# Will this change to a Trainium2 kernel pass its check?

The kernel runs 3 model parts in a row (loftr, citri, dsdec) on the 8 cores of one Trainium2 chip. It is written with Tile and Bass and kept as a source tree under src/, which a build step joins into one file. The check builds it, runs it in the instruction-level simulator with the race detector on, and compares the outputs with a reference. The source before the change passes.

## The change

~~~diff
--- a/src/citri/plan.py
+++ b/src/citri/plan.py
@@ -7,6 +7,6 @@
     "ident gb2 h3p hidp psend wup wdown wgate wupg wuk wukT lat0 lat1 lat2 latT "
 )
 DOWN = (
-    "ident y0o vc2 hid2 precv wdown yT ysum ysb wsq lat3 lat4 lat5 latT "
+    "ones5 ident y0o vc2 hid2 precv wdown yT ysum ysb wsq lat3 lat4 lat5 latT "
 )
 
--- a/src/common/arena.py
+++ b/src/common/arena.py
@@ -35,7 +35,7 @@
     ("qn", [128, 2, 48], BF), ("qr", [64, 2, 48], BF), ("qs", [128, 8, 10, 6], BF), ("qall", [128, 8, 10, 6], BF), ("qpad", [128, 5, 6, 32], BF),
     ("kvs", [48, 72], BF), ("kvall", [6, 8, 72], BF), ("latn", [6, 576], BF), ("lsq", [6, 4], F32), ("krt", [64, 6], BF),
     ("P", [96, 2, 513], BF), ("smx", [96, 2, 8], F32), ("PT", [128, 2, 4, 96], BF), ("pn", [96, 2, 6], BF), ("PTn", [6, 2, 96], BF), ("ctxT", [128, 4, 96], BF),
-    ("y2T", [128, 16, 48], BF), ("y2r", [48, 2048], BF), ("rotT", [64, 6, 513], BF),
+    ("y2T", [128, 16, 48], BF), *((f"y2r{q}", [48, 512], BF) for q in range(4)), ("rotT", [64, 6, 513], BF),
 ]
 PSEND = [("psend", [128, 8, 128], BF)]
 ACT3B = [
@@ -90,6 +90,7 @@
         for name, (offset, shape, dtype) in spots.items():
             setattr(self, name, nc.alloc_sbuf_tensor_at(name, shape, dtype, offset=offset))
         self.lat, self.wuv = [getattr(self, f"lat{b}") for b in range(6)], [getattr(self, f"wuv{b}") for b in range(4)]
+        self.y2r = [getattr(self, f"y2r{q}") for q in range(4)]
         self.bank = [nc.alloc_psum_tensor(f"bank{i}", [128, 512], F32) for i in range(BANKS)]
     def pick(self, names, banks):
         return [getattr(self, n)[:] for n in names.split()] + [self.bank[int(b)][:] for b in banks]
--- a/src/common/kernel.py
+++ b/src/common/kernel.py
@@ -7,7 +7,7 @@
 RING = 8
 SMALL = "gains taps citri dsdec edge x0 x1 loftr keys values issued latent"
 SECTIONS = "state dense pair down gate attend project mlp final"
-MARKS = "state gate kvs qs mixs os hid3 pair y0 rows0 y0r h3 parts rows1 y1"
+MARKS = "state gate kvs qs mixs os hid3 pair y0 rows0 y0r h3 parts rows1 y1 out0 out1 out2 out3"
 ROWS = "y0 y1 fs"
 class Kernel:
     def __init__(self, tc, ins, outs):
--- a/src/dsdec/final.py
+++ b/src/dsdec/final.py
@@ -14,14 +14,14 @@
     nc.vector.wait_ge(k.dve, n.dve)
     nc.vector.tensor_tensor(a.y2T[:, 0:2, :], a.fs[:].rearrange("p (i t) -> p i t", i=2), a.xn[:, 0:2, :], OP.add).then_inc(k.dve, 1)
     nc.vector.wait_ge(k.far.fs, arrivals(1))
-    for h, at in ((0, 2), (1, 8)):
-        end = 8 * h + 8
+    for q in range(4):
+        at, end = max(4 * q, 2), 4 * q + 4
         nc.vector.tensor_tensor(a.y2T[:, at:end, :], o[:, at:end, :], a.xn[:, at:end, :], OP.add).then_inc(k.dve, 1)
-    for h in range(2):
-        nc.tensor.wait_ge(k.dve, n.dve + h + 2)
-        transposes.turn(k, h, ((a.y2T[:, 8 * h + b, :], b * 128) for b in range(8))).then_inc(k.pe, 1)
-    for h, (engine, copy, sem) in enumerate(((nc.scalar, nc.scalar.copy, k.act), (nc.vector, nc.vector.tensor_copy, k.dve))):
-        engine.wait_ge(k.pe, n.pe + h + 1)
-        copy(a.y2r[:, h * 1024:h * 1024 + 1024], a.bf(h)[0:48, :]).then_inc(sem, 1)
-    return n._replace(pe=n.pe + 2, act=n.act + 1, dve=n.dve + 4)
+    for q in range(4):
+        nc.tensor.wait_ge(k.dve, n.dve + q + 2)
+        transposes.turn(k, q, ((a.y2T[:, 4 * q + b, :], b * 128) for b in range(4))).then_inc(k.pe, 1)
+        engine, copy = ((nc.scalar, nc.scalar.copy), (nc.vector, nc.vector.tensor_copy))[q % 2]
+        engine.wait_ge(k.pe, n.pe + q + 1)
+        copy(a.y2r[q][:], a.bf(q)[0:48, 0:512]).then_inc(getattr(k.mark, f"out{q}"), 1)
+    return n._replace(pe=n.pe + 4, dve=n.dve + 5)
 
--- a/src/dsdec/plan.py
+++ b/src/dsdec/plan.py
@@ -3,16 +3,16 @@
     "ident ones5 eps e2r sq sqb vc2 gl wex yT y0o y1T y1r x3f x3 x3q xg vc3 r3 r3c ones10 wq3 wkv qn qr turn wukT rot rotT wgate "
 )
 ATTEND = (
-    "ident eps qall qpad kvall latn lsq gc krt turn latT rotT P smx PT whose pn PTn lat0 lat1 lat2 lat3 lat4 lat5 ctxT wuv0 wuv1 wuv2 "
+    "ones5 ident eps qall qpad kvall latn lsq gc krt turn latT rotT P smx PT whose pn PTn lat0 lat1 lat2 lat3 lat4 lat5 ctxT wuv0 wuv1 wuv2 "
     "wuv3 wo3 wupg fall "
 )
 PROJECT = (
-    "wo3 mixall "
+    "ones5 wo3 mixall "
 )
 MLP = (
-    "oall x3 xn xnq vc3 xg2 ones11 eps r4 wgate wupg wdown3 gt ut tt "
+    "ones5 oall x3 xn xnq vc3 xg2 ones11 eps r4 wgate wupg wdown3 gt ut tt "
 )
 FINAL = (
-    "hidall wdown3 fall fs xn y2T y2r ident "
+    "ones5 hidall wdown3 fall fs xn y2T ident "
 )
 
--- a/src/schedule.py
+++ b/src/schedule.py
@@ -96,6 +96,7 @@
         n = down.own(k, n)
         n = gate.squeeze(k, n, k.mark.gate)
         n = cache.latents(k, n, 3, ((3, 4, 0), (5, 6, 0), (1, 2, 0)))
+        consts.warm(k, 7, 16)
         close(k, n, "down")
     return n
 def third(k, n):
@@ -105,7 +106,7 @@
         stream.run(k, plan3.WGATE, load3.third(k))
         n = gate.excite(k, n)
         n = o = out2.own(k, n)
-        consts.warm(k, 0, 16)
+        consts.warm(k, 0, 22)
         n = gate.forward(k, n)
         n = query3.norm(k, n)
         n = q = query3.project(k, n, k.mark.kvs)
@@ -145,6 +146,7 @@
             n = weights.turn(k, n, t, scaled[t])
         n = context.context(k, n)
         n = context.mix(k, n, k.mark.mixs)
+        consts.warm(k, 3, 24)
         close(k, n, "attend")
     return n
 def run(k):
@@ -164,8 +166,9 @@
     k.tc.no_sync_barrier()
     n = fourth(k, n)
     oproj3.gather_mix(k)
-    with section(k, "project", "4", plan3.PROJECT, ("os", 1, k.a.os[:])):
+    with section(k, "project", "34", plan3.PROJECT, ("os", 1, k.a.os[:])):
         n = oproj3.oproj(k, n, k.mark.os)
+        consts.warm(k, 3, 32)
         close(k, n, "project")
     oproj3.gather_o(k)
     stream.release(k)
@@ -174,17 +177,20 @@
         stream.run(k, plan3.WDOWN, load3.sixth(k))
         n = mlp3.norm(k, n)
         n = mlp3.gate(k, n, k.mark.hid3)
+        consts.warm(k, 5, 24)
         close(k, n, "mlp")
     with solo(k, "y1", k.y1[:, :], k.a.y1r[:]):
         rows.keep(k, out2.places(k, k.y1), k.own.y1)
         rows.landed(k, k.y1, k.far.y1, 2, (k.own.y1, 32), k.mark.y1)
     sent = mlp3.gather_hidden(k)
     rows.store(k, k.y1, k.outs[1], sent)
-    with section(k, "final", "014", plan3.FINAL):
+    with section(k, "final", "01234", plan3.FINAL, *((f"out{q}", 1, k.a.y2r[q][:]) for q in range(4))):
         n = d = down3.down(k, n)
         final.send(k, d)
         k.nc.gpsimd.wait_ge(k.sent.pair, 48)
+        consts.warm(k, 1, 30)
         n = final.total(k, n)
         close(k, n, "final")
-    k.nc.scalar.dma_start(out=k.outs[2][:, :], in_=k.a.y2r[:])
+    for q in range(4):
+        (k.nc.sync if q % 2 else k.nc.scalar).dma_start(out=k.outs[2][:, q * 512:q * 512 + 512], in_=k.a.y2r[q][:])
 
~~~

## Review

The diff adds consts.warm calls with a bank and a count in five sections of src/schedule.py, raises the count of gate's existing call from 16 to 22, and adds ones5 to several section lists. Where is warm defined, which sections already call it, and who names ones5 in src/?

~~~text
$ grep -rnE 'warm\(|ones5' src
src/citri/norm.py:11:    consts.warm(k, 2, 8)
src/citri/norm.py:15:    consts.warm(k, 6, 24)
src/citri/norm.py:20:    consts.warm(k, 6, 18)
src/schedule.py:23:        consts.warm(k, 3, 60)
src/schedule.py:38:        consts.warm(k, 3, 24)
src/schedule.py:108:        consts.warm(k, 0, 16)
src/common/arena.py:14:    ("ident", [128, 128], BF), ("ones5", [128, 128], BF), ("ones10", [128, 128], BF), ("ones11", [128, 128], BF),
src/common/consts.py:8:    for t, v in ((a.ones5[:], 1 / 512), (a.brow[:], 0.0), (a.e0[:], 0.0)):
src/common/consts.py:21:def warm(k, bank, count):
src/common/consts.py:23:        k.nc.tensor.matmul(k.a.f32(bank)[:, 0:128], k.a.ones5[:], k.a.ones5[:], start=True, stop=True)
src/loftr/norm.py:42:    consts.warm(k, 3, 12)
src/loftr/norm.py:44:    consts.warm(k, 3, 14)
src/loftr/mlp.py:14:    consts.warm(k, 1, 6)
src/loftr/mlp.py:17:    n = norms.mean(k, n, a.ones5[:], 7, NP, [a.x1b[:, b, :] for b in range(4)], a.mu1[:])
src/loftr/mlp.py:18:    consts.warm(k, 1, 16)
src/loftr/mlp.py:21:    n = norms.deviation(k, n, a.ones5[:], 0, NP, [(a.c1q[:, b, :], n.act - 1 + b // 2) for b in range(4)], a.eps[:, 0:1], a.rs2[:])
src/loftr/mlp.py:22:    consts.warm(k, 1, 16)
src/loftr/plan.py:3:    "ident ones5 ones10 ones11 e0 eps edge x vr1 vr1b brow vc1 xh st1 mv1 rs1 hT neg ek kk vv qT sn sd wk wv wq wo vr2 vr2b vc2 gl vr3 "
src/loftr/plan.py:7:    "ident e0 eps edge sall sn sd qT neg mixT x brow wo x1b ones5 mu1 c1 c1q rs2 h2 gb1 vc1 wmup hid1 wmdown y0c y0o "
src/dsdec/plan.py:3:    "ident ones5 eps e2r sq sqb vc2 gl wex yT y0o y1T y1r x3f x3 x3q xg vc3 r3 r3c ones10 wq3 wkv qn qr turn wukT rot rotT wgate "
~~~

The grep showed warm at src/common/consts.py:21-23, a matmul of ones5 by ones5 into columns 0:128 of a bank, and calls in schedule.py lines 23, 38 and 108 before the change. What does schedule.py do around each added call, and which banks does each section hold?

~~~text
$ cat -n src/schedule.py | sed -n '80,159p'
80	        k.nc.gpsimd.nop().then_inc(k.mark.rows0, 1)
81	    k.tc.no_sync_barrier()
82	    with section(k, "pair", "01234567", plan2.PAIR):
83	        n = vectors.pads(k, n)
84	        n = cache.keys(k, n, 4)
85	        n = cache.latents(k, n, 0, ((5, 6, 0), (7, 4, 0), (5, 6, 2)))
86	        n = up.run(k, n, False)
87	        n = down.partial(k, n)
88	        close(k, n, "pair")
89	    k.tc.no_sync_barrier()
90	    pair.parts(k, n)
91	    with solo(k, "y0", k.y0[:, :], k.a.y0r[:]):
92	        rows.keep(k, out.places(k, k.y0), k.own.y0)
93	        rows.landed(k, k.y0, k.far.y0, 3, (k.own.y0, 48), k.mark.y0)
94	    rows.store(k, k.y0, k.outs[0])
95	    with section(k, "down", "01234567", plan2.DOWN, ("gate", 3, a.e2s[:])):
96	        n = down.own(k, n)
97	        n = gate.squeeze(k, n, k.mark.gate)
98	        n = cache.latents(k, n, 3, ((3, 4, 0), (5, 6, 0), (1, 2, 0)))
99	        close(k, n, "down")
100	    return n
101	def third(k, n):
102	    a = k.a
103	    with section(k, "gate", "01234567", plan3.GATE, ("kvs", 1, a.kvs[:]), ("qs", 2, a.qs[:])):
104	        stream.behind(k, 2)
105	        stream.run(k, plan3.WGATE, load3.third(k))
106	        n = gate.excite(k, n)
107	        n = o = out2.own(k, n)
108	        consts.warm(k, 0, 16)
109	        n = gate.forward(k, n)
110	        n = query3.norm(k, n)
111	        n = q = query3.project(k, n, k.mark.kvs)
112	        n = query3.absorb(k, n, k.mark.qs)
113	        for sem, value in ((k.act, q.act), (k.dve, q.dve), (k.mark.qs, 2)):
114	            k.nc.tensor.wait_ge(sem, value)
115	        n = d = out2.rest(k, n)
116	        n = cache.rotary(k, n, (7, 3, 4))
117	        n = out2.turn(k, n, o.pool, d.dve)
118	        close(k, n, "gate")
119	    return n
120	def fourth(k, n):
121	    with section(k, "attend", "01234567", plan3.ATTEND, ("mixs", 1, k.a.mixs[:])):
122	        stream.behind(k, 3)
123	        stream.run(k, plan3.WUV, load3.fourth(k))
124	        n = p = scores.pack(k, n)
125	        n = final.blank(k, n)
126	        k.nc.tensor.wait_ge(k.act, p.act)
127	        k.nc.tensor.wait_ge(k.dve, p.dve)
128	        n = a = scores.scores(k, n, 0, 1)
129	        n = b = scores.scores(k, n, 1, 1)
130	        n = latent.run(k, n)
131	        k.nc.tensor.wait_ge(k.dve, n.dve)
132	        n = c = scores.scores(k, n, 0, 0)
133	        n = d = scores.scores(k, n, 1, 0)
134	        shifted = []
135	        for t, counts in enumerate(((a.pe, c.pe), (b.pe, d.pe))):
136	            n = weights.shift(k, n, t, counts)
137	            shifted.append(n.dve)
138	        scaled = []
139	        for t in range(2):
140	            n = w = weights.powers(k, n, t, shifted[t])
141	            n = weights.divide(k, n, t, w.act)
142	            n = weights.new(k, n, t)
143	            scaled.append(n.dve)
144	        for t in range(2):
145	            n = weights.turn(k, n, t, scaled[t])
146	        n = context.context(k, n)
147	        n = context.mix(k, n, k.mark.mixs)
148	        close(k, n, "attend")
149	    return n
150	def run(k):
151	    n = first(k)
152	    state.gather(k)
153	    stream.release(k)
154	    n = second(k, n)
155	    n = half(k, n)
156	    gate.gather(k)
157	    stream.release(k)
158	    n = third(k, n)
159	    query3.scatter(k)
~~~

The lines show the existing warm on bank 0 and the sections, each ended by close, but not the tail with project, mlp and final. Splitting y2r in src/common/arena.py might move bytes, and ones5 may lie under reused space. Where do the arena lists place ones5, y2r, rotT and the later-section tiles?

~~~text
$ cat -n src/common/arena.py | sed -n '10,89p'
10	        out[name] = (base, shape, dtype)
11	        base += -(-size // 32) * 32
12	    return out, base
13	CONST = [
14	    ("ident", [128, 128], BF), ("ones5", [128, 128], BF), ("ones10", [128, 128], BF), ("ones11", [128, 128], BF),
15	    ("e0", [128, 182], BF), ("edge", [128, 4], F32), ("eps", [128, 2], F32), ("brow", [128, 4, 512], BF),
16	    ("vr1", [8, 128], BF), ("vr1b", [20, 128], BF), ("vc1", [128, 28], F32), ("vr2", [88, 128], BF), ("vr2b", [57, 128], BF), ("vc2", [128, 145], F32),
17	    ("vr3", [32, 128], BF), ("vc3", [128, 32], F32), ("turn", [64, 64], BF), ("gc", [6, 512], BF), ("whose", [96, 2, 6], BF), ("cs", [64, 2], F32), ("csb", [64, 2], BF),
18	]
19	ACT1 = [
20	    ("x", [128, 2, 512], BF), ("xh", [128, 2, 512], BF), ("st1", [128, 2, 6], F32), ("mv1", [128, 2, 2], F32), ("rs1", [128, 2], F32),
21	    ("hT", [128, 4, 182], BF), ("neg", [128, 2, 512], F32), ("ek", [128, 2, 512], BF), ("kk", [128, 2, 512], BF), ("vv", [128, 2, 4, 129], BF),
22	    ("ssend", [128, 4, 65], BF), ("sall", [128, 8, 260], BF), ("sn", [128, 4, 128], BF), ("sd", [128, 4, 128], BF),
23	    ("qT", [128, 4, 182], BF), ("mixT", [128, 4, 182], BF), ("x1b", [128, 4, 182], BF), ("c1", [128, 4, 182], BF), ("c1q", [128, 4, 182], BF),
24	    ("mu1", [128, 182], F32), ("rs2", [128, 182], F32), ("h2", [128, 4, 183], BF), ("gb1", [128, 8], F32), ("hid1", [128, 8, 182], BF),
25	]
26	KEEP = [("y0c", [128, 4, 182], BF), ("y0o", [128, 4, 160], BF), ("y0r", [128, 2, 512], BF)]
27	ACT2 = [
28	    ("ub", [128, 8, 128], BF), ("c2", [128, 8, 128], BF), ("c2q", [128, 8, 128], BF), ("mu2", [128, 128], F32), ("rs3", [128, 128], F32), ("h3", [128, 8, 129], BF), ("gb2", [128, 8], F32), ("h3p", [128, 8, 129], BF),
29	    ("hid2", [128, 8, 128], BF), ("hidp", [128, 8, 128], BF), ("precv", [128, 8, 128], BF), ("yT", [128, 8, 128], BF), ("ysum", [128, 8], F32), ("ysb", [128, 8], BF),
30	    ("e2s", [128, 73], BF), ("e2r", [128, 8, 73], BF), ("sq", [128, 4], F32), ("sqb", [128, 1], BF), ("gl", [128, 3, 8], F32),
31	    ("y1T", [128, 8, 128], BF), ("y1r", [128, 1024], BF),
32	]
33	ACT3 = [
34	    ("x3f", [128, 8, 48], F32), ("x3", [128, 8, 48], BF), ("x3q", [128, 8, 48], BF), ("xg", [128, 16, 48], BF), ("r3", [128, 48], F32), ("r3c", [48, 1], F32),
35	    ("qn", [128, 2, 48], BF), ("qr", [64, 2, 48], BF), ("qs", [128, 8, 10, 6], BF), ("qall", [128, 8, 10, 6], BF), ("qpad", [128, 5, 6, 32], BF),
36	    ("kvs", [48, 72], BF), ("kvall", [6, 8, 72], BF), ("latn", [6, 576], BF), ("lsq", [6, 4], F32), ("krt", [64, 6], BF),
37	    ("P", [96, 2, 513], BF), ("smx", [96, 2, 8], F32), ("PT", [128, 2, 4, 96], BF), ("pn", [96, 2, 6], BF), ("PTn", [6, 2, 96], BF), ("ctxT", [128, 4, 96], BF),
38	    ("y2T", [128, 16, 48], BF), ("y2r", [48, 2048], BF), ("rotT", [64, 6, 513], BF),
39	]
40	PSEND = [("psend", [128, 8, 128], BF)]
41	ACT3B = [
42	    ("mixs", [128, 16, 6], BF), ("mixall", [128, 8, 96], BF), ("os", [128, 2, 48], BF), ("oall", [128, 8, 96], BF),
43	    ("xn", [128, 16, 48], F32), ("xnq", [128, 16, 48], BF), ("xg2", [128, 16, 48], BF), ("r4", [128, 48], F32),
44	    ("gt", [128, 3, 48], F32), ("tt", [128, 3, 48], F32), ("ut", [128, 3, 48], F32), ("hid3", [128, 3, 48], BF), ("fs", [128, 96], BF),
45	]
46	W1 = [("wk", [128, 4, 512], BF), ("wv", [128, 4, 512], BF), ("wq", [128, 4, 512], BF), ("wo", [128, 4, 512], BF)]
47	W1B = [("wdown", [128, 8, 1024], BF)]
48	W1C = [("wo3", [128, 16, 256], BF), ("hidall", [128, 8, 144], BF), ("fall", [128, 8, 96], BF)]
49	W2 = [("wmup", [128, 4, 1024], BF), ("wmdown", [128, 8, 512], BF)]
50	W2B = [("wgate", [128, 16, 384], BF)]
51	W3 = [("wup", [128, 8, 1024], BF)]
52	W3B = [(f"wuv{b}", [128, 2048], BF) for b in range(4)]
53	W4 = [("wupg", [128, 16, 384], BF)]
54	DIAG = [("diag", [128, 8, 11, 128], BF)]
55	DIAGB = [("latT", [128, 6, 4, 513], BF)]
56	OWN = [("wq3", [128, 16, 384], BF), ("wsq", [128, 8, 128], BF), ("wex", [128, 1024], BF), *((f"lat{b}", [128, 4, 512], BF) for b in range(6)), ("rot", [128, 6, 4, 64], BF),
57	       ("wkv", [128, 16, 72], BF), ("wuk", [128, 4, 2, 128], BF), ("wukT", [128, 2, 512], BF)]
58	LATE = [("wdown3", [128, 24, 256], BF)]
59	def plan():
60	    spots, marks = {}, {}
61	    def put(mark, base, items, room=None):
62	        got, end = lay(base, *items)
63	        assert room is None or end <= base + room, (mark, end - base, room)
64	        spots.update(got)
65	        marks[mark] = end
66	        return end
67	    a = put("const", BASE, CONST)
68	    b = max(put("act1", a, ACT1), put("act3", a, ACT3))
69	    put("psend", a, PSEND)
70	    c = put("keep", b, KEEP)
71	    d = put("act2", c, ACT2)
72	    put("act3b", c, ACT3B, 12832)
73	    e = put("w1", d, W1)
74	    put("w1b", d, W1B, e - d)
75	    put("w1c", d, W1C, e - d)
76	    f = put("w2", e, W2)
77	    put("w2b", e, W2B, f - e)
78	    h = put("w3", f, W3)
79	    put("w3b", f, W3B, h - f)
80	    f = put("w4", h, W4)
81	    g = max(put("diag", f, DIAG), put("diagb", f, DIAGB))
82	    put("own", g, OWN)
83	    put("late", g, LATE, 12288)
84	    return spots, marks
85	class Arena:
86	    def __init__(self, nc):
87	        spots, marks = plan()
88	        0 and print({k: v - BASE for k, v in marks.items()}, "room", END - BASE)
89	        self.slab = nc.alloc_sbuf_tensor("slab", [128, (END - BASE) // 2 - 64], BF)
~~~

The lines place ones5 in CONST, which ends at a before the overlaid lists start; four 1024-byte parts fill the 4096 bytes y2r had, so rotT keeps its offset. Open hazards: each warm bank's last reader, mark out0 to out3 counts, final's added banks, queue order. What surrounds mlp and final, and which banks does mlp hold?

~~~text
$ cat -n src/schedule.py | sed -n '156,192p'
156	    gate.gather(k)
157	    stream.release(k)
158	    n = third(k, n)
159	    query3.scatter(k)
160	    stream.release(k)
161	    with solo(k, "rows1", k.y1[:, :], k.a.y1r[:]):
162	        rows.send(k, out2.places(k, k.y1), k.far.y1, k.sent.y1)
163	        k.nc.gpsimd.nop().then_inc(k.mark.rows1, 1)
164	    k.tc.no_sync_barrier()
165	    n = fourth(k, n)
166	    oproj3.gather_mix(k)
167	    with section(k, "project", "4", plan3.PROJECT, ("os", 1, k.a.os[:])):
168	        n = oproj3.oproj(k, n, k.mark.os)
169	        close(k, n, "project")
170	    oproj3.gather_o(k)
171	    stream.release(k)
172	    with section(k, "mlp", "235", plan3.MLP, ("hid3", 1, k.a.hid3[:])):
173	        stream.behind(k, 4)
174	        stream.run(k, plan3.WDOWN, load3.sixth(k))
175	        n = mlp3.norm(k, n)
176	        n = mlp3.gate(k, n, k.mark.hid3)
177	        close(k, n, "mlp")
178	    with solo(k, "y1", k.y1[:, :], k.a.y1r[:]):
179	        rows.keep(k, out2.places(k, k.y1), k.own.y1)
180	        rows.landed(k, k.y1, k.far.y1, 2, (k.own.y1, 32), k.mark.y1)
181	    sent = mlp3.gather_hidden(k)
182	    rows.store(k, k.y1, k.outs[1], sent)
183	    with section(k, "final", "014", plan3.FINAL):
184	        n = d = down3.down(k, n)
185	        final.send(k, d)
186	        k.nc.gpsimd.wait_ge(k.sent.pair, 48)
187	        n = final.total(k, n)
188	        close(k, n, "final")
189	    k.nc.scalar.dma_start(out=k.outs[2][:, :], in_=k.a.y2r[:])
~~~

The diff puts consts.warm on bank 5 straight after mlp3.gate in the mlp section, where mlp3 is likely src/dsdec/mlp.py beside the diff's src/dsdec/final.py. Which engine reads bank 5 there last, and does the tensor engine wait for that reader before it returns?

~~~text
$ cat -n src/dsdec/mlp.py | sed -n '1,50p'
1	from src.common import exchange, stream
2	from src.common.gemm import block, product
3	from src.common.ops import AF, OP, spread
4	from src.dsdec.config import VEC
5	from src.dsdec.plan import WGATE, WUP
6	def norm(k, n):
7	    nc, a = k.nc, k.a
8	    o = a.oall[:].rearrange("p r (i t) -> p (r i) t", i=2)
9	    half = (slice(0, 8), slice(8, 16))
10	    for h in half:
11	        nc.vector.tensor_tensor(a.xn[:, h, :], a.x3[:], o[:, h, :], OP.add).then_inc(k.dve, 1)
12	    for i, h in enumerate(half):
13	        nc.scalar.wait_ge(k.dve, n.dve + i + 1)
14	        nc.scalar.activation(out=a.xnq[:, h, :], in_=a.xn[:, h, :], func=AF.Square).then_inc(k.act, 1)
15	        g = a.vc3[:, VEC["g_m"] + 8 * i:VEC["g_m"] + 8 * i + 8]
16	        nc.vector.wait_ge(k.dve, n.dve + i + 1)
17	        nc.vector.tensor_tensor(a.xg2[:, h, :], a.xn[:, h, :], spread(g, 2, 48), OP.mult).then_inc(k.dve, 1)
18	    product(k, a.f32(5)[:, 0:48], ((a.ones11[:], a.xnq[:, b, :], *[(k.act, n.act + b // 8 + 1)] * (b % 8 == 0)) for b in range(16))).then_inc(k.pe, 1)
19	    nc.scalar.wait_ge(k.pe, n.pe + 1)
20	    nc.scalar.activation(out=a.r4[:], in_=a.f32(5)[:, 0:48], func=AF.Ln, bias=a.eps[:, 1:2]).then_inc(k.act, 1)
21	    nc.scalar.wait_ge(k.act, n.act + 3)
22	    nc.scalar.activation(out=a.r4[:], in_=a.r4[:], func=AF.Exp, scale=-0.5).then_inc(k.act, 1)
23	    nc.scalar.preload_act_table_set("exp_and_others")
24	    return n._replace(pe=n.pe + 1, act=n.act + 4, dve=n.dve + 4)
25	def gate(k, n, mark):
26	    nc, a = k.nc, k.a
27	    for w, load, bank in ((a.wgate, WGATE, 2), (a.wupg, WUP, 3)):
28	        stream.wait(nc.tensor, k, load)
29	        for o in range(3):
30	            ins = product(k, a.f32(bank)[:, o * 48:o * 48 + 48], ((block(w, i, o), a.xg2[:, i, :], *[(k.dve, n.dve - 1 + i // 8)] * (i % 8 == 0)) for i in range(16)))
31	        ins.then_inc(k.pe, 1)
32	    nc.vector.wait_ge(k.act, n.act)
33	    for i, (out, bank) in enumerate(((a.gt, 2), (a.ut, 3))):
34	        nc.vector.wait_ge(k.pe, n.pe + i + 1)
35	        nc.vector.tensor_tensor(out[:], a.f32(bank)[:, 0:144].rearrange("p (o t) -> p o t", o=3), spread(a.r4[:], 1, 3), OP.mult).then_inc(k.dve, 1)
36	    nc.scalar.wait_ge(k.dve, n.dve + 1)
37	    nc.scalar.activation(out=a.tt[:], in_=a.gt[:], func=AF.Tanh, scale=0.5).then_inc(k.act, 1)
38	    nc.vector.wait_ge(k.act, n.act + 1)
39	    nc.vector.scalar_tensor_tensor(a.tt[:], a.tt[:], 1.0, a.gt[:], OP.add, OP.mult).then_inc(k.dve, 1)
40	    nc.vector.wait_ge(k.dve, n.dve + 3)
41	    nc.vector.scalar_tensor_tensor(a.hid3[:], a.tt[:], 0.5, a.ut[:], OP.mult, OP.mult).then_inc(mark, 1)
42	    return n._replace(pe=n.pe + 2, act=n.act + 1, dve=n.dve + 3)
43	def gather_hidden(k):
44	    return exchange.broadcast(k.tc, (k.a.hidall[:], k.a.hid3[:].rearrange("p o t -> p (o t)"), exchange.GATHER))
~~~

In mlp.py norm, scalar's Ln at line 20 reads bank 5 columns 0:48; gate's tensor products at lines 27-31 show waits on dve and stream loads, none on k.act. mlp held banks 2, 3 and 5. Does warm, at consts.py:21-23, itself wait for anything before it writes columns 0:128?

~~~text
$ cat -n src/common/consts.py | sed -n '1,30p'
1	import concourse.bass as bass
2	import numpy as np
3	from src.common.ops import AF, OP
4	from src.loftr.config import ROWS
5	from src.common import transposes
6	def fixed(k, n):
7	    nc, a = k.nc, k.a
8	    for t, v in ((a.ones5[:], 1 / 512), (a.brow[:], 0.0), (a.e0[:], 0.0)):
9	        nc.vector.memset(t, v).then_inc(k.dve, 1)
10	    nc.vector.wait_ge(k.dve, n.dve + 3)
11	    for t, v in ((a.e0[0:1, :], 1.0), (a.eps[:, 0:1], 1e-5), (a.eps[:, 1:2], 1e-6)):
12	        nc.vector.memset(t, v).then_inc(k.dve, 1)
13	    nc.gpsimd.memset(a.ident[:], 0.0).then_inc(k.pool, 1)
14	    nc.gpsimd.wait_ge(k.pool, n.pool + 1)
15	    nc.gpsimd.affine_select(out=a.ident[:], in_=a.ident[:], compare_op=OP.not_equal, fill=1.0, base=0, pattern=[[-1, 128]], channel_multiplier=1).then_inc(k.pool, 1)
16	    return n._replace(dve=n.dve + 6, pool=n.pool + 2)
17	def means(k, n):
18	    for t, v in ((k.a.ones10[:], 1 / 1024), (k.a.ones11[:], 1 / 2048)):
19	        k.nc.vector.memset(t, v).then_inc(k.dve, 1)
20	    return n._replace(dve=n.dve + 2)
21	def warm(k, bank, count):
22	    for i in range(count):
23	        k.nc.tensor.matmul(k.a.f32(bank)[:, 0:128], k.a.ones5[:], k.a.ones5[:], start=True, stop=True)
24	def edges(k, engine, pid):
25	    table = np.ones((8, 128, 4), np.float32)
26	    own = np.zeros(256, np.float32)
27	    for first, count, before, after in ROWS:
28	        own[first + before:first + count - after] = 1
29	    table[:, :, 0], table[:, :, 1] = own[:128], own[128:]
30	    table[0, :, 2] = 0
~~~

The product helper that mlp.py imports from src/common/gemm.py and stream.wait from src/common/stream.py could put a hidden wait on the tensor engine between the Ln at mlp.py:20 and warm on bank 5. What does each do on the engine, and which tensor waits name k.act in src/?

~~~text
$ grep -rnE 'def product|def block|def wait|def behind|def run\(k, (plan|load|s)|tensor\.wait_ge|engine\.wait_ge|wait_ge\(sem|def section|def close|def solo' src
src/citri/down.py:9:    nc.tensor.wait_ge(k.dve, n.dve)
src/citri/down.py:14:            nc.tensor.wait_ge(k.act, n.act + o - 3)
src/citri/norm.py:7:        engine.wait_ge(k.pe, pe - 2 + i)
src/citri/norm.py:12:    nc.tensor.wait_ge(k.act, n.act)
src/citri/norm.py:13:    nc.tensor.wait_ge(k.dve, n.dve)
src/citri/gate.py:15:    nc.tensor.wait_ge(k.dve, n.dve + 1)
src/citri/gate.py:29:    nc.tensor.wait_ge(k.act, n.act + 1)
src/citri/conv.py:14:        engine.wait_ge(k.act, n.act)
src/citri/conv.py:15:        engine.wait_ge(k.dve, n.dve)
src/citri/conv.py:24:    nc.tensor.wait_ge(k.act, n.act)
src/citri/conv.py:25:    nc.tensor.wait_ge(k.dve, n.dve)
src/citri/conv.py:26:    nc.tensor.wait_ge(k.pool, n.pool - 3)
src/citri/up.py:11:        nc.tensor.wait_ge(k.pair.h3, HALF)
src/citri/up.py:15:            nc.tensor.wait_ge(k.act, n.act + o - 3)
src/citri/load.py:11:    k.nc.tensor.wait_ge(k.small.taps, 16)
src/citri/load.py:12:    k.nc.tensor.wait_ge(k.act, n.act)
src/citri/load.py:15:    k.nc.tensor.wait_ge(k.small.citri, 112)
src/citri/out.py:18:        nc.tensor.wait_ge(*((k.pool, pool) if b < 4 else (k.dve, dve - 7 + b)))
src/schedule.py:22:        k.nc.tensor.wait_ge(k.dve, 1)
src/schedule.py:114:            k.nc.tensor.wait_ge(sem, value)
src/schedule.py:126:        k.nc.tensor.wait_ge(k.act, p.act)
src/schedule.py:127:        k.nc.tensor.wait_ge(k.dve, p.dve)
src/schedule.py:131:        k.nc.tensor.wait_ge(k.dve, n.dve)
src/common/sections.py:2:def section(k, name, banks, names, *ready):
src/common/sections.py:5:def solo(k, mark, *tensors):
src/common/sections.py:7:def close(k, n, name):
src/common/sections.py:9:        engine.wait_ge(sem, count)
src/common/gemm.py:1:def product(k, out, pieces, start=True, stop=True, shared=False):
src/common/gemm.py:5:            k.nc.tensor.wait_ge(sem, value)
src/common/gemm.py:8:def block(w, i, o, size=128):
src/common/stream.py:8:            sp.wait_ge(sem, value)
src/common/stream.py:12:def wait(engine, k, i):
src/common/stream.py:13:    engine.wait_ge(*landed(k, i))
src/common/stream.py:18:def behind(k, i):
src/common/rows.py:14:                pool.wait_ge(sem, value)
src/common/rows.py:19:                pool.wait_ge(sem, engines(arm) * count)
src/common/rows.py:24:        sp.wait_ge(sem, value)
src/loftr/norm.py:21:    nc.tensor.wait_ge(k.dve, n.dve + 1)
src/loftr/norm.py:26:def blocks(k, t, half):
src/loftr/norm.py:39:    nc.tensor.wait_ge(k.small.gains, 32)
(70 lines in all)
~~~

consts.py:21-23 shows warm issues bare matmuls with no wait and no increment. The grep points to stream.py:12-13, where wait calls landed, and to stream.py:8, where the loading queue waits on a semaphore. Can a landed count in mlp.py:28 follow from the Ln at line 20?

~~~text
$ cat -n src/common/stream.py | sed -n '1,40p'
1	from src.common.kernel import RING
2	def run(k, first, loads):
3	    sp = k.nc.sync
4	    for i, (out, src, credits) in enumerate(loads, first):
5	        if i >= RING:
6	            sp.wait_ge(k.ring[i % RING], 16 * (i // RING))
7	        for sem, value in credits:
8	            sp.wait_ge(sem, value)
9	        sp.dma_start(out=out, in_=src).then_inc(k.ring[i % RING], 16)
10	def landed(k, i):
11	    return k.ring[i % RING], 16 * (i // RING + 1)
12	def wait(engine, k, i):
13	    engine.wait_ge(*landed(k, i))
14	def release(k):
15	    k.tc.no_sync_barrier()
16	    k.nc.gpsimd.nop().then_inc(k.go, 1)
17	    k.tc.no_sync_barrier()
18	def behind(k, i):
19	    k.nc.sync.wait_ge(k.go, i)
~~~

The grep also points to sections.py:2-9, where section, solo and close sit, and stream.py is being read for landed. The out0 to out3 marks replace act and dve increments, so how does close wait on counts, and how do section's ready entries wait on each mark?

~~~text
$ cat -n src/common/sections.py | sed -n '1,40p'
1	CLOSERS = 4
2	def section(k, name, banks, names, *ready):
3	    done = {(getattr(k.fin, name), CLOSERS): k.a.pick(names, banks)} | {(getattr(k.mark, m), value): [tensor] for m, value, tensor in ready}
4	    return k.tc.tile_critical(name=name, done=done)
5	def solo(k, mark, *tensors):
6	    return k.tc.tile_critical(name=mark, done={(getattr(k.mark, mark), 1): list(tensors)})
7	def close(k, n, name):
8	    for engine, sem, count in ((k.nc.tensor, k.pe, n.pe), (k.nc.scalar, k.act, n.act), (k.nc.vector, k.dve, n.dve), (k.nc.gpsimd, k.pool, n.pool)):
9	        engine.wait_ge(sem, count)
10	        engine.nop().then_inc(getattr(k.fin, name), 1)
~~~

Final's hunk moves the transposes to banks q from 0 to 3 while schedule.py warms bank 1 between down3.down and final.total. Which banks do the lines of src/dsdec/final.py read, on which engine, and with what waits on the counters before the hunk?

~~~text
$ cat -n src/dsdec/final.py | sed -n '1,40p'
1	from src.common.ops import OP
2	from src.common import transposes
3	from src.common.cores import arrivals
4	from src.common.rows import to_rank0
5	def blank(k, n):
6	    k.nc.gpsimd.memset(k.a.fall[:], 0.0).then_inc(k.pool, 1)
7	    return n._replace(pool=n.pool + 1)
8	def send(k, n):
9	    places = [[(k.a.fall[:, r, :], k.a.fs[:])] for r in range(8)]
10	    to_rank0(k, places, ((k.dve, n.dve),), k.far.fs, k.sent.fs, ((k.sent.y0, 3), (k.sent.y1, 2), (k.sent.fs, 1)))
11	def total(k, n):
12	    nc, a = k.nc, k.a
13	    o = a.fall[:].rearrange("p r (i t) -> p (r i) t", i=2)
14	    nc.vector.wait_ge(k.dve, n.dve)
15	    nc.vector.tensor_tensor(a.y2T[:, 0:2, :], a.fs[:].rearrange("p (i t) -> p i t", i=2), a.xn[:, 0:2, :], OP.add).then_inc(k.dve, 1)
16	    nc.vector.wait_ge(k.far.fs, arrivals(1))
17	    for h, at in ((0, 2), (1, 8)):
18	        end = 8 * h + 8
19	        nc.vector.tensor_tensor(a.y2T[:, at:end, :], o[:, at:end, :], a.xn[:, at:end, :], OP.add).then_inc(k.dve, 1)
20	    for h in range(2):
21	        nc.tensor.wait_ge(k.dve, n.dve + h + 2)
22	        transposes.turn(k, h, ((a.y2T[:, 8 * h + b, :], b * 128) for b in range(8))).then_inc(k.pe, 1)
23	    for h, (engine, copy, sem) in enumerate(((nc.scalar, nc.scalar.copy, k.act), (nc.vector, nc.vector.tensor_copy, k.dve))):
24	        engine.wait_ge(k.pe, n.pe + h + 1)
25	        copy(a.y2r[:, h * 1024:h * 1024 + 1024], a.bf(h)[0:48, :]).then_inc(sem, 1)
26	    return n._replace(pe=n.pe + 2, act=n.act + 1, dve=n.dve + 4)
~~~

stream.py:2-13 shows a load waits on its own credits and, from index RING on, on ring counts; sections.py:7-10 shows close waiting on all four counters; final.py lines 11-26 name banks 0 and 1. Which load file and index serve WGATE and WUP, and which banks do the other dsdec files read?

~~~text
$ grep -rnE '(WGATE|WUP|WDOWN|WUV) *=|WGATE, WUP|a\.wupg|a\.wgate|f32\([0-9a-z]|bf\([0-9a-z]' src/dsdec
src/dsdec/latent.py:13:    nc.tensor.transpose(a.bf(0)[0:64, 24:30], kv[:, 512:576], a.ident[0:6, 0:6])
src/dsdec/latent.py:16:        ins = nc.tensor.transpose(a.bf(0)[:, c * 6:c * 6 + 6], a.latn[:, c * 128:c * 128 + 128], a.ident[0:6, 0:6])
src/dsdec/latent.py:19:    nc.vector.tensor_copy(a.krt[:], a.bf(0)[0:64, 24:30]).then_inc(k.dve, 1)
src/dsdec/latent.py:21:    nc.tensor.matmul(a.f32(1)[0:64, 0:6], a.turn[:], a.krt[:], start=True, stop=True).then_inc(k.pe, 1)
src/dsdec/latent.py:22:    nc.vector.tensor_copy(a.latT[:, :, :, NEW], a.bf(0)[:, 0:24].rearrange("p (c b) -> p b c", c=4)).then_inc(k.dve, 1)
src/dsdec/latent.py:24:    nc.vector.tensor_copy(a.rotT[:, :, NEW], a.f32(1)[0:64, 0:6]).then_inc(k.dve, 1)
src/dsdec/down.py:10:        ins = product(k, a.f32(4)[:, i * 48:i * 48 + 48], ((block(a.wdown3, 3 * r + o, i)[0:p], a.hidall[0:p, r, o * 48:o * 48 + 48]) for r, o, p in rows))
src/dsdec/down.py:13:    nc.vector.tensor_copy(a.fs[:], a.f32(4)[:, 0:96]).then_inc(k.dve, 1)
src/dsdec/query.py:15:    product(k, a.f32(2)[:, 0:48], ((a.ones10[:], a.x3q[:, b, :]) for b in range(8))).then_inc(k.pe, 1)
src/dsdec/query.py:16:    product(k, a.f32(3)[0:48, 0:1], ((a.x3q[:, b, :], a.ones10[:, 0:1]) for b in range(8))).then_inc(k.pe, 1)
src/dsdec/query.py:17:    for i, (out, src, m) in enumerate(((a.r3[:], a.f32(2)[:, 0:48], 128), (a.r3c[:], a.f32(3)[0:48, 0:1], 48))):
src/dsdec/query.py:25:    q, r, kv = a.f32(4)[:, 0:96], a.f32(5)[0:64, 0:96], a.f32(6)[0:48, 0:72]
src/dsdec/query.py:47:            ins = nc.tensor.matmul(a.f32(7)[:, at:at + 48], a.wukT[:, h, c * 128:c * 128 + 128], a.qn[:, h, :], start=True, stop=True)
src/dsdec/query.py:50:    nc.tensor.matmul(a.f32(0)[0:64, 0:96], a.turn[:], a.qr[:].rearrange("p h t -> p (h t)"), start=True, stop=True).then_inc(k.pe, 1)
src/dsdec/query.py:53:    nc.scalar.copy(qs[:, 0:8], a.f32(7)[:, 0:384].rearrange("p (i s b) -> p i s b", i=8, s=8)).then_inc(mark, 1)
src/dsdec/query.py:55:    nc.vector.tensor_copy(qs[0:64, 8:10], a.f32(0)[0:64, 0:96].rearrange("p (i s b) -> p i s b", i=2, s=8)).then_inc(mark, 1)
src/dsdec/final.py:25:        copy(a.y2r[:, h * 1024:h * 1024 + 1024], a.bf(h)[0:48, :]).then_inc(sem, 1)
src/dsdec/mlp.py:5:from src.dsdec.plan import WGATE, WUP
src/dsdec/mlp.py:18:    product(k, a.f32(5)[:, 0:48], ((a.ones11[:], a.xnq[:, b, :], *[(k.act, n.act + b // 8 + 1)] * (b % 8 == 0)) for b in range(16))).then_inc(k.pe, 1)
src/dsdec/mlp.py:20:    nc.scalar.activation(out=a.r4[:], in_=a.f32(5)[:, 0:48], func=AF.Ln, bias=a.eps[:, 1:2]).then_inc(k.act, 1)
src/dsdec/mlp.py:27:    for w, load, bank in ((a.wgate, WGATE, 2), (a.wupg, WUP, 3)):
src/dsdec/mlp.py:30:            ins = product(k, a.f32(bank)[:, o * 48:o * 48 + 48], ((block(w, i, o), a.xg2[:, i, :], *[(k.dve, n.dve - 1 + i // 8)] * (i % 8 == 0)) for i in range(16)))
src/dsdec/mlp.py:35:        nc.vector.tensor_tensor(out[:], a.f32(bank)[:, 0:144].rearrange("p (o t) -> p o t", o=3), spread(a.r4[:], 1, 3), OP.mult).then_inc(k.dve, 1)
src/dsdec/plan.py:1:WQ, WUK, LAT, ROT, WGATE, WUV, WO, WUP, WDOWN = 9, 10, 11, 17, 18, 19, 23, 24, 25
src/dsdec/vectors.py:38:    for t in (k.a.wgate, k.a.wupg):
src/dsdec/weights.py:17:    bank = a.bf(2 + t)
src/dsdec/cache.py:9:    nc.vector.tensor_copy(a.wukT[:].rearrange("p h c -> p (h c)"), a.bf(bank)).then_inc(k.dve, 1)
src/dsdec/cache.py:16:            bank = a.bf(pair[h])
src/dsdec/cache.py:33:        bank = a.bf(banks[i])
src/dsdec/load.py:14:    return [columns_of(k, k.a.wgate, "gate")]
src/dsdec/load.py:16:    return [*(values(k, b) for b in range(4)), (k.a.wo3[:], k.ins["dsdec_w_o"].rearrange("(b p) c -> p b c", p=128), ()), columns_of(k, k.a.wupg, "up")]
src/dsdec/context.py:10:            bank = a.f32(c // 2)
src/dsdec/context.py:21:        copy(a.ctxT[:, 2 * h:2 * h + 2, :].rearrange("p c n -> p (c n)"), a.f32(h)[:, 0:192]).then_inc(sem, 1)
src/dsdec/context.py:30:        ins = product(k, a.f32(2)[:, h * 6:h * 6 + 6], ((a.wuv[c][:, h * 128:h * 128 + 128], a.ctxT[:, c, h:96:16]) for c in range(4)))
src/dsdec/context.py:33:    nc.vector.tensor_copy(a.mixs[:].rearrange("p h b -> p (h b)"), a.f32(2)[:, 0:96]).then_inc(mark, 1)
src/dsdec/oproj.py:10:        ins = product(k, a.f32(4)[:, i * 48:i * 48 + 48], ((block(a.wo3, h, i), a.mixall[:, :, h * 6:h * 6 + 6]) for h in range(16)))
src/dsdec/oproj.py:13:    nc.vector.tensor_copy(a.os[:].rearrange("p i t -> p (i t)"), a.f32(4)[:, 0:96]).then_inc(mark, 1)
~~~

plan.py:1 gives WGATE 18 and WUP 24, loaded in load.py:14-16; sixth's first index is WDOWN 25, so no later load feeds those waits. Some dsdec bank uses are listed, none from scores.py, whose scores schedule.py:128 calls: final's down reads bank 4, oproj bank 4. What uses bank 7 in src/citri's down and gate, and who touches PT and bank 2 + t in attend?

~~~text
$ grep -rnE 'a\.PT\b|a\.PT\[|\(7\)|, 7,|f32\((o|[a-z]+ %|[0-9] [+])|bf\([0-9] [+]|\b7\)|nc\.tensor\.wait_ge\(k\.(act|dve), n\.(act|dve) [-+]' src
src/citri/down.py:12:        out = a.f32(4 + o % 4)[:, 0:128]
src/citri/down.py:14:            nc.tensor.wait_ge(k.act, n.act + o - 3)
src/citri/down.py:22:        out = a.f32(o)[:, 0:128]
src/citri/down.py:28:        nc.vector.scalar_tensor_tensor(a.yT[:, o, :], a.f32(o)[:, 0:128], bias, a.precv[:, o, :], OP.add, OP.add, accum_out=a.ysum[:, o:o + 1]).then_inc(k.dve, 1)
src/citri/gate.py:15:    nc.tensor.wait_ge(k.dve, n.dve + 1)
src/citri/gate.py:29:    nc.tensor.wait_ge(k.act, n.act + 1)
src/citri/plan.py:1:WUP, WDOWN, WSQ, WEX = 4, 6, 7, 8
src/citri/conv.py:4:BANKS = (0, 1, 7)
src/citri/conv.py:30:        if b in (2, 5, 7):
src/citri/up.py:13:        out = a.f32(o % 4)
src/citri/up.py:15:            nc.tensor.wait_ge(k.act, n.act + o - 3)
src/citri/load.py:13:    return consts.turn(k, n, k.a.vr2, 88, 7, k.a.vc2[:, 0:88])
src/loftr/norm.py:21:    nc.tensor.wait_ge(k.dve, n.dve + 1)
src/loftr/norm.py:41:    n = g = consts.turn(k, n, k.a.vr1, 8, 7, k.a.vc1[:, 0:8])
src/loftr/query.py:12:            out = a.f32(4 + h)[:, (b % 2) * NP:(b % 2) * NP + NP]
src/loftr/query.py:17:        nc.vector.tensor_scalar(a.neg[:, h, 0:2 * NP], a.f32(4 + h)[:, 0:2 * NP], 0.0, None, OP.min).then_inc(k.dve, 1)
src/loftr/query.py:23:        nc.vector.scalar_tensor_tensor(a.qT[:, 2 * h:2 * h + 2, :].rearrange("p b c -> p (b c)"), a.f32(4 + h)[:, 0:2 * NP], 0.0, ek, OP.max, OP.add).then_inc(k.dve, 1)
src/loftr/query.py:30:                nc.tensor.wait_ge(k.act, n.act - 1 + i)
src/loftr/query.py:31:                nc.tensor.wait_ge(k.dve, n.dve - 1 + i)
src/loftr/query.py:37:        nc.scalar.activation(out=den, in_=a.f32(3 + h)[:, 0:2 * NP], func=AF.Ln, bias=a.eps[:, 1:2]).then_inc(k.act, 1)
src/loftr/query.py:42:        nc.vector.tensor_tensor(a.mixT[:, 2 * h:2 * h + 2, :].rearrange("p b c -> p (b c)"), a.f32(1 + h)[:, 0:2 * NP], den, OP.mult).then_inc(k.dve, 1)
src/loftr/kv.py:4:KEYS, VALUES = (2, 3), (6, 7)
src/loftr/mlp.py:8:    half = [a.f32(5 + h)[:, 0:2 * NP].rearrange("p (b c) -> p b c", b=2) for h in range(2)]
src/loftr/mlp.py:17:    n = norms.mean(k, n, a.ones5[:], 7, NP, [a.x1b[:, b, :] for b in range(4)], a.mu1[:])
src/loftr/mlp.py:32:        out = a.f32(1 + o % 4)
src/loftr/mlp.py:34:            nc.tensor.wait_ge(k.act, n.act + o - 3)
src/loftr/mlp.py:48:        out = a.f32(5 + o // 2)[:, at:at + NP]
src/loftr/mlp.py:55:        src = a.f32(5 + o // 2)[:, (o % 2) * NP:(o % 2) * NP + NP]
src/loftr/out.py:12:        k.nc.vector.tensor_copy(k.a.y0r[:m, t, :], k.a.bf(4 + t)[:m, 0:512]).then_inc(k.dve, 1)
src/loftr/oproj.py:8:        return nc.tensor.matmul(a.f32(5 + b // 2)[:, at + cols.start:at + cols.stop], w, x, start=start, stop=stop, skip_group_check=True)
src/loftr/oproj.py:16:        nc.tensor.wait_ge(k.dve, n.dve - 1 + h)
src/dsdec/latent.py:14:    nc.tensor.wait_ge(k.dve, n.dve + 1)
src/dsdec/latent.py:20:    nc.tensor.wait_ge(k.dve, n.dve + 2)
src/dsdec/query.py:14:    nc.tensor.wait_ge(k.act, n.act + 1)
src/dsdec/query.py:43:    nc.tensor.wait_ge(k.dve, n.dve - 1)
src/dsdec/query.py:47:            ins = nc.tensor.matmul(a.f32(7)[:, at:at + 48], a.wukT[:, h, c * 128:c * 128 + 128], a.qn[:, h, :], start=True, stop=True)
src/dsdec/query.py:53:    nc.scalar.copy(qs[:, 0:8], a.f32(7)[:, 0:384].rearrange("p (i s b) -> p i s b", i=8, s=8)).then_inc(mark, 1)
src/dsdec/final.py:21:        nc.tensor.wait_ge(k.dve, n.dve + h + 2)
src/dsdec/vectors.py:12:    return consts.turn(k, n, k.a.vr3, 32, 7, k.a.vc3[:])
src/dsdec/weights.py:17:    bank = a.bf(2 + t)
(43 lines in all)
~~~

The grep showed down.py:28 reading bank 7 on vector and gate.py:15 making tensor wait for a dve count above n.dve, likely covering that read; it did not show who reads weights.py:17's bank 2 + t, so attend's bank 3 stays open. Bank 5 in mlp has no wait between reader and writer. Does the check report that pair as unordered?

## Verdict

1. The change splits y2r into four tiles with marks out0 to out3 and adds warm matmuls. consts.py:21-23 gives warm no wait and no increment; it writes columns 0:128 of its bank.
2. Memory: arena.py:14 keeps ones5 in CONST, before the overlays; four 1024-byte parts equal y2r's 4096 bytes, so rotT stays.
3. Final: old dve +4 becomes +5, one plus four adds; tensor waits n.dve+q+2, copies wait n.pe+q+1. down.py:10-13 of dsdec uses bank 4, so in final bank 1 is next written, after its warm, by tensor's own transposes, and the copy that reads it waits for them. Sections 34 and 01234 claim the added banks.
4. Project: oproj.py:10-13 uses bank 4, warm bank 3. Down: gate.py:15 likely orders the bank 7 read of citri/down.py:28. Gate's longer bank 0 warm was not traced to its last readers. Attend's bank 3 (weights.py:17) stays open, likely covered by context's waits.
5. Mlp weighs most. Scalar's Ln, mlp.py:20, reads bank 5 columns 0:48. Before the change nothing wrote bank 5 again before close. Tensor then passes mlp.py:28-30, waiting for xg2's dve counts and WGATE 18 and WUP 24, whose loads (load.py:14-16) stand ahead of the Ln in program order. No k.act wait on tensor covers the Ln; close's wait stands after warm. Warm's write to columns 0:48 is therefore unordered with that read: a data race.

Forecast: data race.

## The check

~~~text
tile_stack_loftr_citri_dsdec.py: 49 modules, 1559 lines
E   concourse.bass_interp.WorkerRaceCondition: Worker process crashed during simulation: 1 (exit code 1), 2 (exit code 1), 3 (exit code 1), 4 (exit code 1), 5 (exit code 1), 6 (exit code 1), 7 (exit code 1), 8 (exit code 1)
E   Worker 1 raised bass_rust.PsumBankConflict: PSUM bank conflict (core 0): PE WRITE(bank5) and the earlier Activation READ(bank5) both use PSUM bank 5, partitions 0-31, and nothing orders them: the earlier instruction is Activation instruction #125 and engine PE is only synchronized with Activation instructions through #124. Two engines may not access one 2048-byte PSUM bank within the same 32-partition quadrant at the same time, reads included and whether or not their bytes overlap (here partitions 0-127 on Activation and 0-127 on PE): the bank is one single-ported RAM per partition and the hardware does not arbitrate. On trn2 the NEFF runs to completion and NRT reports TRAINIUM_NC_ERROR_TYPE_PSUM_COLLISION (NRT_EXEC_COMPLETED_WITH_ERR, code 1004), a colliding read can return corrupted data and a colliding Activation or DVE write is mostly dropped; measured for every pairing of a PE write, an Activation read or write and a DVE read or write in one block, clean across quadrants and across banks. Order the two with a semaphore wait, or put them on different banks. (neuron-cc's sched
E   Prior Instruction I-4688 : ACT Activation wait:S[fin_attend]>=4 out=[dt.float32@timed_kernel/r4_199_set:[[48, 128], [1, 48]]] in=[dt.float32@bank5_set:[[512, 128], [1, 48]], dt.float32@timed_kernel/eps_100_set+1:[[2, 128], [1, 1]], 1, 0] func=ActivationFunctionType.Ln  update:S[at_act]++1 layer=timed_kernel
E   Current Instruction I-4813 :  PE Matmult out=[dt.float32@bank5_set:[[512, 128], [1, 128]]] in=[dt.bfloat16@timed_kernel/ones5_95_set:[[128, 128], [1, 128]], dt.bfloat16@timed_kernel/ones5_95_set:[[128, 128], [1, 128]]] start_tensor_calc=True stop_tensor_calc=True tile_size=(128, 128) tile_position=(0, 0)  layer=timed_kernel
E   Prior READ AP: PhysicalAccessPattern(ap=[[512, 128], [1, 48]], offset=0, dtype=dt.float32, dynamic_ap_info=None, memref='bank5', memsetref='bank5_set', shape_register=None, bass_ap=None)
E   Current WRITE AP: PhysicalAccessPattern(ap=[[512, 128], [1, 128]], offset=0, dtype=dt.float32, dynamic_ap_info=None, memref='bank5', memsetref='bank5_set', shape_register=None, bass_ap=None)
E   Prior Instruction Traceback:
E     File "test_sim_stack_loftr_citri_dsdec.py", line 1161, in test_tile_stack_loftr_citri_dsdec
E       _rtest()
E     File "test_sim_stack_loftr_citri_dsdec.py", line 867, in test_tile_stack_loftr_citri_dsdec
E       _ret = tile_stack_loftr_citri_dsdec_kernel(tc, ins, outs)
E     File "src/main.py:9, in tile_stack_loftr_citri_dsdec_kernel
E       schedule__run(common_kernel__Kernel(tc, ins, outs))
E     File "src/schedule.py:178, in schedule__run
E       n = dsdec_mlp__norm(k, n)
E     File "src/dsdec/mlp.py:20, in dsdec_mlp__norm
E       nc.scalar.activation(out=a.r4[:], in_=a.f32(5)[:, 0:48], func=common_ops__AF.Ln, bias=a.eps[:, 1:2]).then_inc(k.act, 1)
E   Current Instruction Traceback:
E     File "test_sim_stack_loftr_citri_dsdec.py", line 1161, in test_tile_stack_loftr_citri_dsdec
E       _rtest()
E     File "test_sim_stack_loftr_citri_dsdec.py", line 867, in test_tile_stack_loftr_citri_dsdec
E       _ret = tile_stack_loftr_citri_dsdec_kernel(tc, ins, outs)
E     File "src/main.py:9, in tile_stack_loftr_citri_dsdec_kernel
E       schedule__run(common_kernel__Kernel(tc, ins, outs))
E     File "src/schedule.py:180, in schedule__run
E       common_consts__warm(k, 5, 24)
E     File "src/common/consts.py:23, in common_consts__warm
E       k.nc.tensor.matmul(k.a.f32(bank)[:, 0:128], k.a.ones5[:], k.a.ones5[:], start=True, stop=True)
E   (The other workers' errors are in this exception's `raised`, and on stderr.)
1 failed
~~~

## Finding the cause

Yes, the check reported that pair: a PE write of bank 5 from consts.py:23, called at schedule.py:180, against scalar's Ln read at mlp.py:20, as an unordered PsumBankConflict. Tensor was ordered behind Activation instruction 124, and the Ln is 125. Does the check pass when tensor waits for norm's returned act count before that warm?

The message names a PsumBankConflict on bank 5: the PE write at consts.py:23, reached from schedule.py:180, and the Activation read of the Ln at mlp.py:20, with nothing ordering them. The added consts.warm(k, 5, 24) after mlp3.gate set it off. In norm the squares bring k.act to n.act + 2, and tensor waits for those at mlp.py:18; the Ln is n.act + 3 and the Exp n.act + 4, the count norm returns. Tensor then runs gate's products, whose waits at mlp.py:28-30 are on loads and dve, so it reaches warm known to be behind the second square and not behind the Ln. The cure makes tensor wait for norm's returned act count just before warm, leaving gate's products unhindered.

~~~diff
--- a/src/schedule.py
+++ b/src/schedule.py
@@ -175,8 +175,9 @@
     with section(k, "mlp", "235", plan3.MLP, ("hid3", 1, k.a.hid3[:])):
         stream.behind(k, 4)
         stream.run(k, plan3.WDOWN, load3.sixth(k))
-        n = mlp3.norm(k, n)
+        n = r = mlp3.norm(k, n)
         n = mlp3.gate(k, n, k.mark.hid3)
+        k.nc.tensor.wait_ge(k.act, r.act)
         consts.warm(k, 5, 24)
         close(k, n, "mlp")
     with solo(k, "y1", k.y1[:, :], k.a.y1r[:]):
~~~

The bank 5 conflict goes away, since the Ln and the Exp precede the warm matmuls, and no cycle arises because the Ln needs a tensor increment issued earlier, at mlp.py:18. The rest, with final's four copies and stores, likely passes.

~~~text
tile_stack_loftr_citri_dsdec.py: 49 modules, 1560 lines
Relative error of output 0 in the simulator: 2.718e-03
Relative error of output 1 in the simulator: 3.253e-03
Relative error of output 2 in the simulator: 4.538e-03
1 passed
~~~

The fix was run again with one part left out at a time (lines of the changed kernel):
- src/schedule.py:178: needed; without it: E   NameError: name 'r' is not defined
- src/schedule.py:180: needed; without it: E   concourse.bass_interp.WorkerRaceCondition: Worker process crashed during simulation: 1 (exit code 1), 2 (exit code 1), 3 (exit code 1), 4 (exit code 1), 5 (exit code 1), 6 (exit code 1), 7 (exit c

## Why

The change adds consts.warm(k, 5, 24) after mlp3.gate in src/schedule.py. At src/common/consts.py:23, warm issues tensor matmuls into columns 0:128 of bank 5 with no wait of its own. Scalar's Ln at src/dsdec/mlp.py:20 reads columns 0:48 of that bank, and tensor's waits in gate cover loads and k.dve counts, not the Ln's k.act increment. The failed run named this pair in a PsumBankConflict: PE was synchronized with Activation through instruction 124, and the Ln was 125. With a tensor wait on k.act for norm's returned count before warm, the kernel passed; without that line the run again ended in WorkerRaceCondition, its pair not printed.

In these versions the run failed where warm's bank 5 matmuls in mlp were not ordered after the Ln's read, and passed where they were absent or tensor first waited for norm's act count.

Read before the verdict: src/schedule.py:80-159, src/common/arena.py:10-89, src/schedule.py:156-192, src/dsdec/mlp.py:1-50, src/common/consts.py:1-30, src/common/stream.py:1-40, src/common/sections.py:1-40, src/dsdec/final.py:1-40.
